# Will this change to a Trainium2 kernel pass its check?

The kernel runs 3 model parts in a row (bitnet, griffin, tinyllama) on the 8 cores of one Trainium2 chip. It is written with Tile and Bass and kept as a source tree under src/, which a build step joins into one file. The check builds it, runs it in the instruction-level simulator with the race detector on, and compares the outputs with a reference. The source before the change passes.

## The change

~~~diff
--- a/src/bitnet/attend.py
+++ b/src/bitnet/attend.py
@@ -11,13 +11,12 @@
     a, b = f.banks[2 * (head % 2)], f.banks[2 * (head % 2) + 1]
     return a[:, 0:128], a[:, 128:384], b[:64, 0:320]
 def project(f, m, w, s, head):
-    bank, halves = f.banks[4 + head % 2], (w.wq0, w.wq1, w.wq2, w.wq3)[2 * (head // 2) :][:2]
+    bank, wq = f.banks[4 + head % 2], (w.wq0, w.wq1, w.wq2, w.wq3)
     for k in range(20):
-        t = halves[k // 10]
-        at = 128 * (head % 2)
-        inst = f.nc.tensor.matmul(bank[:, :320], lhsT=t[:, k % 10, at : at + 128], rhs=m.hT[:, k, :], start=k == 0, stop=k == 19)
+        lhsT = wq[k // 5][:, k % 5, 128 * head : 128 * (head + 1)]
+        inst = f.nc.tensor.matmul(bank[:, :320], lhsT=lhsT, rhs=m.hT[:, k, :], start=k == 0, stop=k == 19)
     n = f.pe.up(inst)
-    s.finish(f.pe, n, *halves, m.hT, bank)
+    s.finish(f.pe, n, *wq, m.hT, bank)
     return n
 def score(f, m, s, head, rotated=0):
     nc, q = f.nc, (m.q0, m.q1)[head % 2]
--- a/src/bitnet/loads.py
+++ b/src/bitnet/loads.py
@@ -26,8 +26,7 @@
         parts = [(t[:, :, 128 * j : 128 * (j + 1)], s[rows, bass.ds(group * 128, 128)].rearrange("(k p) c -> p k c", p=128)) for j, s in enumerate((k, v))]
         loads.append((t, parts))
     for i, t in enumerate((w.wq0, w.wq1, w.wq2, w.wq3)):
-        rows = slice(1280 * (i % 2), 1280 * (i % 2 + 1))
-        loads.append((t, [(t[:], q[rows, bass.ds(group * 512 + 256 * (i // 2), 256)].rearrange("(k p) c -> p k c", p=128))]))
+        loads.append((t, [(t[:], q[640 * i : 640 * (i + 1), bass.ds(group * 512, 512)].rearrange("(k p) c -> p k c", p=128))]))
     return loads
 def columns(f, t, rows):
     pid, pair = f.ids.pid(f.nc.sync), f.ids.pair(f.nc.sync)
--- a/src/bitnet/plan.py
+++ b/src/bitnet/plan.py
@@ -64,7 +64,7 @@
     "wd3": ("tail", 18432, [128, 4, 384]),
 }
 for _i in range(4):
-    WEIGHTS[f"wq{_i}"] = ("front", 10240 + 5120 * _i, [128, 10, 256])
+    WEIGHTS[f"wq{_i}"] = ("front", 10240 + 5120 * _i, [128, 5, 512])
     WEIGHTS[f"wo{_i}"] = ("side", 3840 * _i, [128, 5, 384])
 for _j in range(3):
     WEIGHTS[f"wd{_j}"] = ("tail", 6144 * _j, [128, 8, 384])
--- a/src/common/stream.py
+++ b/src/common/stream.py
@@ -20,7 +20,12 @@
             s.finish(line, line.at, tensor)
             landed.append((line, line.at))
         return landed
-    def load(self, name, loads, engine=None):
+    def load(self, name, loads, engine=None, behind=()):
         with section(self.f, name) as s:
+            if behind:
+                sp = self.f.nc.sync
+                sp.keepalive_nop([sp.lower_ap(t[:]) for t in behind])
             self.issue(s, loads, engine=engine)
+            if behind:
+                s.finish(self.ring[(self.turn - 1) % RING], self.ring[(self.turn - 1) % RING].at, *behind)
 
--- a/src/schedule.py
+++ b/src/schedule.py
@@ -37,6 +37,7 @@
         griffin(f, b, g, gw, e, t, tw)
         tinyllama(f, e, t, tw)
 def bitnet(f, m, b, w, g, gw):
+    hidden, lower = bitnet_loads.gate_weights(f, w), bitnet_loads.down_weights(f, w)
     f.stream.load("bitnet_tokens", [vectors.first_load(f)] + bitnet_loads.tokens(f, m))
     tables.load_alone(f, tables.LOGS)
     f.stream.load("bitnet_tables", bitnet_loads.tables(f, m), engine=f.nc.scalar)
@@ -49,19 +50,20 @@
     mixed = [t[:] for t in (m.mixG0, m.mixG1, m.mixG2, m.mixG3)]
     mine = (m.mix0, m.mix1, m.mix2, m.mix3)
     with gather(f, mixed) as wire:
-        attend.first(f, m, w, bitnet_loads.own_columns(f, m) + [vectors.rest_load(f)] + bitnet_loads.out_weights(f, w))
-        f.stream.load("bitnet_hidden", bitnet_loads.gate_weights(f, w))
+        attend.first(f, m, w, bitnet_loads.own_columns(f, m) + [vectors.rest_load(f)] + bitnet_loads.out_weights(f, w) + hidden[:4])
         for i in (1, 2):
             attend.step(f, m, w, i)
             wire.send(mixed[i - 1], mine[i - 1][:], EACH)
         down.clear_repeats(f, w)
-        f.stream.load("bitnet_down", bitnet_loads.down_weights(f, w))
+        f.stream.load("behind_mix0", hidden[4:], behind=[m.mixG0])
         attend.last_softmaxes(f, m)
-        f.stream.load("griffin_branches", griffin_loads.branches(f, gw))
+        f.stream.load("behind_mix1", lower[:1], behind=[m.mixG1])
         for h in (2, 3):
             mix_out.early(f, m, w, h - 2)
             attend.last_values(f, m, h)
             wire.send(mixed[h], mine[h][:], EACH)
+            if h == 2:
+                f.stream.load("behind_mix2", lower[1:2], behind=[m.mixG2])
     lift.turn_own(f, m)
     vectors.turn(f, False)
     with gather(f, [b.zG0[:], b.zG1[:], b.zG2[:], b.stats[:]]) as wire:
@@ -73,7 +75,8 @@
     warm.wait(f, "z", 4)
     low, high = b.remG[:64, 1:9, :], b.remG[64:, 0:8, :]
     with gather(f, [b.hidG0[:], b.hidG1[:], b.hidG2[:], low, high]) as wire:
-        gate_up.run(f, b, w, griffin_loads.gate_r(f, gw) + griffin_loads.hidden(f, gw))
+        f.stream.load("behind_z", lower[2:] + griffin_loads.branches(f, gw), behind=[b.zG0, b.zG1, b.zG2])
+        gate_up.run(f, b, w, [])
         for landing, hid in ((b.hidG0, b.hid0), (b.hidG1, b.hid1), (b.hidG2, b.hid2)):
             wire.send(landing[:], hid[:], EACH)
         wire.send(low, b.rem[:64, :], EACH)
@@ -81,49 +84,56 @@
     prepare.run(f, g)
     warm.wait(f, "hid", 10)
     with gather(f, [g.xG0[:], g.xG1[:], g.stats[:]]) as wire:
-        down.run(f, b, w, g, griffin_loads.gate_i(f, gw) + griffin_loads.out(f, gw))
+        f.stream.load("behind_hid", griffin_loads.gate_r(f, gw) + griffin_loads.gate_i(f, gw), behind=[b.hidG0, b.hidG1, b.hidG2, b.remG])
+        down.run(f, b, w, g, [])
         wire.send(g.xG0[:], g.z0[:], EACH)
         wire.send(g.xG1[:], g.z1[:], EACH)
         wire.send(g.stats[:], g.row[:1, :], ROW)
 def griffin(f, b, g, w, e, t, tw):
-    k, v = tiny_loads.past(f, e)
+    k, _ = tiny_loads.past(f, e)
+    hidden, lower = griffin_loads.hidden(f, w), griffin_loads.down(f, w)
     warm.wait(f, "x0", 14, bank=6)
     with gather(f, [g.uG0[:], g.uG1[:]]) as wire:
-        branches.run(f, g, w, griffin_loads.down(f, w))
+        f.stream.load("behind_x0", griffin_loads.out(f, w) + hidden[:1], behind=[g.xG0, g.xG1])
+        branches.run(f, g, w, [])
         wire.send(g.uG0[:], g.u0[:], EACH)
         wire.send(g.uG1[:], g.u1[:], EACH)
     back = f.place("bitnet_back", hand_back.PLAN)
     hand_back.turn(f, b, back)
     warm.wait(f, "u", 14)
     with gather(f, [g.mG0[:], g.mG1[:]]) as wire:
-        gates.run(f, g, w, [k])
+        f.stream.load("behind_u", hidden[1:], behind=[g.uG0, g.uG1])
+        gates.run(f, g, w, [])
         wire.send(g.mG0[:], g.m0[:], EACH)
         wire.send(g.mG1[:], g.m1[:], EACH)
     tiny_prepare.mask(f, e)
     f.ids.read(f.nc.scalar)
     warm.wait(f, "m", 24)
     with gather(f, [g.zG0[:], g.zG1[:], g.stats[:]]) as wire:
+        f.stream.load("behind_m", lower[:1], behind=[g.mG0, g.mG1])
         griffin_mix_out.run(f, g, w, (b.y0, b.y1), [])
         wire.send(g.zG0[:], g.zb0[:], EACH)
         wire.send(g.zG1[:], g.zb1[:], EACH)
         wire.send(g.stats[:], g.row[:1, :], ROW)
-    tiny_prepare.turn_keys(f, e, (0, 1, 2), (0, 1, 2))
     own, shared = hand_back.landings(f)
     with gather(f, [own[:], shared[:]]) as wire:
         wire.send(own[:], back.own[:], WHOLE)
         wire.send(shared[:], back.shared[:], WHOLE)
     warm.wait(f, "z1", 18)
-    landings = [x[:] for x in (g.hidG0, g.hidG1, g.hidG2, g.hidG3)]
+    landings_of = [g.hidG0, g.hidG1, g.hidG2, g.hidG3]
+    landings = [x[:] for x in landings_of]
     with gather(f, landings) as wire:
-        griffin_gate_up.run(f, g, w, [v] + tiny_loads.keys_values(f, tw) + tiny_loads.queries(f, tw))
+        f.stream.load("behind_z1", lower[1:] + [k] + tiny_loads.keys_values(f, tw), behind=[g.zG0, g.zG1])
+        griffin_gate_up.run(f, g, w, [])
         for landing, hid in zip(landings, (g.hid0, g.hid1, g.hid2, g.hid3)):
             wire.send(landing, hid[:], EACH)
     hand_back.store(f, own, shared)
-    tiny_prepare.turn_keys(f, e, (3, 4, 5, 6), (1, 2, 3, 5))
+    tiny_prepare.turn_keys(f, e, (0, 1, 2, 3, 4, 5), (1, 2, 3, 5, 6, 7))
     tiny_prepare.rotation(f, t)
-    warm.wait(f, "hid2", 18)
+    warm.wait(f, "hid2", 12)
     with gather(f, [t.xG[:], e.stats[:]]) as wire:
-        griffin_down.run(f, g, w, e, tiny_loads.out(f, tw))
+        f.stream.load("behind_hid2", tiny_loads.queries(f, tw), behind=landings_of)
+        griffin_down.run(f, g, w, e, [])
         wire.send(t.xG[:], e.z[:], "R p j t -> S p R j t")
         wire.send(e.stats[:], e.row[:1, :], ROW)
     residual.turn(f, g, e)
@@ -132,11 +142,12 @@
     with gather(f, [own[:]]) as wire:
         griffin_back.turn(f, g, back)
         wire.send(own[:], back.own[:], WHOLE)
-    tiny_prepare.turn_keys(f, e, (7, 8, 9, 10, 11), (5, 6, 7, 5, 6))
+    tiny_prepare.turn_keys(f, e, (6, 7, 8, 9, 10, 11), (5, 6, 7, 5, 6, 7))
     warm.wait(f, "x3", 8)
     griffin_back.store(f, own)
 def tinyllama(f, e, t, w):
     t = t.__class__({**vars(t), **vars(e)})
+    f.stream.load("behind_x3", [tiny_loads.past(f, e)[1]] + tiny_loads.out(f, w), behind=[t.xG])
     qkv.run(f, t, w)
     with gather(f, [t.mixG[:]]) as wire:
         tiny_attend.run(f, t)
~~~

## Review

The diff adds a behind parameter to load in src/common/stream.py, with a keepalive_nop on nc.sync and a finish on self.ring[(self.turn - 1) % RING]. How do issue, ring and turn work in this file, and on which engines do the loads run?

~~~text
$ cat -n src/common/stream.py | sed -n '1,40p'
1	from src.common.lines import Line, section
2	RING = 8
3	class Stream:
4	    def __init__(self, f):
5	        self.f = f
6	        self.ring = [Line(f.tc, f"load{i}") for i in range(RING)]
7	        self.turn = 0
8	    def issue(self, s, loads, after=None, engine=None):
9	        landed = []
10	        engine = engine or self.f.nc.sync
11	        if after and loads:
12	            engine.wait_ge(after[0].sem, after[1])
13	        for tensor, parts in loads:
14	            line = self.ring[self.turn % RING]
15	            self.turn += 1
16	            if line.at:
17	                engine.wait_ge(line.sem, line.at)
18	            for out, src in parts:
19	                line.up(engine.dma_start(out=out, in_=src), 16)
20	            s.finish(line, line.at, tensor)
21	            landed.append((line, line.at))
22	        return landed
23	    def load(self, name, loads, engine=None):
24	        with section(self.f, name) as s:
25	            self.issue(s, loads, engine=engine)
~~~

Stream.issue waits on each ring line's previous count before reusing it, on nc.sync unless engine is passed, and calls s.finish with the tensor. Line and section come from src/common/lines.py by the import on line 1. What does finish do with the tensors, and what does section do at entry?

~~~text
$ cat -n src/common/lines.py | sed -n '1,70p'
1	from contextlib import contextmanager
2	class Line:
3	    def __init__(self, tc, name):
4	        self.sem, self.at = tc.alloc_semaphore(name), 0
5	    def up(self, inst, by=1):
6	        inst.then_inc(self.sem, by)
7	        self.at += by
8	        return self.at
9	class Section:
10	    def __init__(self):
11	        self.done = {}
12	    def finish(self, line, value, *tensors):
13	        self.done.setdefault((line.sem, value), []).extend(t[:] for t in tensors)
14	@contextmanager
15	def section(f, name):
16	    lines = f.engines + f.stream.ring
17	    for line in lines:
18	        line.at = 0
19	    s = Section()
20	    with f.tc.tile_critical(name=name, done=s.done):
21	        yield s
22	        for line in lines:
23	            if line.at:
24	                s.done.setdefault((line.sem, line.at), [])
~~~

Section.finish only records tensors under a semaphore and value handed to tile_critical as done, and section zeroes each line's count at entry. The diff passes gather landings such as m.mixG0 as behind within a gather; the gather helper is likely in src/common/exchange.py beside stream.py. When is a landing marked written, and does a behind load inside the with block wait for it?

~~~text
$ cat -n src/common/exchange.py | sed -n '1,60p'
1	from contextlib import contextmanager
2	GROUP = [list(range(8))]
3	class Wire:
4	    def __init__(self, cc):
5	        self.cc, self.sems = cc, iter(cc.sems)
6	    def send(self, landing, source, pattern):
7	        sem = next(self.sems)
8	        inc = self.cc.remote_dma_broadcast_einops(landing, source, remote_sem=sem, repeat=pattern)
9	        self.cc.wait_inc(sem, inc, acquire=[landing])
10	@contextmanager
11	def gather(f, landings):
12	    f.gathers += 1
13	    with f.tc.collective(replica_groups=GROUP, shared_outs=landings, sems=len(landings), stream=f.gathers % 2) as cc:
14	        yield Wire(cc)
~~~

exchange.py shows gather is tc.collective with the landings as shared_outs, and send ends with wait_inc acquiring the landing; whether a behind load waits for it is not shown there. In which files are the library's collective, wait_inc, tile_critical and keepalive_nop defined, and does a line there state the order for a landing?

~~~text
$ grep -rnE 'def (collective|wait_inc|tile_critical|keepalive_nop|lower_ap|remote_dma_broadcast_einops)|shared_outs|acquire=' lib/concourse
(library or docs, not printed)
~~~

The grep listed tile_critical in tile_rust.pyi line 849, but that line does not state the order for a landing; that stays open. The plan hunk moves wq to 5 by 512 and hidden[:4] enters attend.first. Which tiles share the front, side and tail bytes with wq and the gate weights in src/bitnet/plan.py?

~~~text
$ cat -n src/bitnet/plan.py | sed -n '1,80p'
1	from src.common.arena import F32
2	FRONT = {
3	    "x0": ("stem", 0, [128, 2560]),
4	    "x1": ("stem", 5120, [128, 2560]),
5	    "x2": ("stem", 10240, [128, 2560]),
6	    "hT": ("stem", 15360, [128, 20, 320]),
7	    "junk": ("work", 0, [128, 2560]),
8	    "cs": ("work", 5120, [128, 2, 3, 64]),
9	    "css": ("work", 6656, [128, 2, 3, 128]),
10	    "turns": ("work", 8192, [128, 2, 320]),
11	    "ss": ("work", 9472, [128, 4], F32),
12	    "rs": ("work", 9504, [128, 4], F32),
13	    "xo": ("work", 9536, [128, 3, 256]),
14	    "xs": ("work", 11072, [128, 2, 128]),
15	    "xT": ("work", 12736, [128, 800]),
16	    "k": ("pair", 5120, [128, 320]),
17	    "vT": ("pair", 5760, [128, 320]),
18	    "v": ("pair", 6400, [128, 3, 128]),
19	}
20	for _b in (0, 1):
21	    for _i, _n in enumerate(("swap", "t1", "t2", "q")):
22	        FRONT[f"{_n}{_b}"] = ("pair", 2560 * _b + 640 * _i, [128, 320])
23	    FRONT[f"p{_b}"] = ("pair", 7168 + 1408 * _b, [128, 704])
24	    FRONT[f"pT{_b}"] = ("pair", 9984 + 1152 * _b, [128, 576])
25	    FRONT[f"peak{_b}"] = ("pair", 14848 + 96 * _b, [128, 4], F32)
26	    FRONT[f"sum{_b}"] = ("pair", 14880 + 96 * _b, [128, 4], F32)
27	    FRONT[f"inv{_b}"] = ("pair", 14912 + 96 * _b, [128, 4], F32)
28	for _h in range(4):
29	    FRONT[f"mix{_h}"] = ("pair", 12288 + 640 * _h, [128, 320])
30	    FRONT[f"mixG{_h}"] = ("wide", 5120 * _h, [128, 8, 320])
31	BACK = {
32	    "x1": ("work", 0, [128, 800], F32),
33	    "z0": ("work", 3200, [128, 320]),
34	    "z1": ("work", 3840, [128, 320]),
35	    "z2": ("work", 4480, [128, 160]),
36	    "sq": ("work", 4800, [128, 800]),
37	    "rbc": ("work", 6400, [128, 320], F32),
38	    "rem": ("work", 9600, [128, 320]),
39	    "y0": ("work", 10240, [128, 320]),
40	    "y1": ("work", 10880, [128, 320]),
41	    "y2": ("work", 11520, [128, 160]),
42	    "stats": ("last", 16384, [8, 480], F32),
43	    "row": ("last", 18304, [8, 480], F32),
44	    "zG0": ("stem", 0, [128, 8, 320]),
45	    "zG1": ("stem", 5120, [128, 8, 320]),
46	    "zG2": ("stem", 10240, [128, 8, 160]),
47	    "remG": ("wide", 15360, [128, 9, 320]),
48	}
49	for _j in range(3):
50	    BACK[f"hid{_j}"] = ("work", 7680 + 640 * _j, [128, 320])
51	    BACK[f"hidG{_j}"] = ("wide", 5120 * _j, [128, 8, 320])
52	for _b in (0, 1):
53	    for _i, _n in enumerate(("g", "g2", "u")):
54	        BACK[f"{_n}{_b}"] = ("pair", 1280 * (3 * _b + _i), [128, 320], F32)
55	WEIGHTS = {
56	    "wkv0": ("front", 0, [128, 10, 256]),
57	    "wkv1": ("front", 5120, [128, 10, 256]),
58	    "wg0": ("deep", 0, [128, 8, 496]),
59	    "wu0": ("deep", 7936, [128, 8, 368]),
60	    "wg1": ("deep", 13824, [128, 8, 496]),
61	    "wu1": ("deep", 21760, [128, 8, 368]),
62	    "wg2": ("deep", 27648, [128, 4, 496]),
63	    "wu2": ("deep", 31616, [128, 4, 368]),
64	    "wd3": ("tail", 18432, [128, 4, 384]),
65	}
66	for _i in range(4):
67	    WEIGHTS[f"wq{_i}"] = ("front", 10240 + 5120 * _i, [128, 10, 256])
68	    WEIGHTS[f"wo{_i}"] = ("side", 3840 * _i, [128, 5, 384])
69	for _j in range(3):
70	    WEIGHTS[f"wd{_j}"] = ("tail", 6144 * _j, [128, 8, 384])
~~~

plan.py shows wq0 to wq3 keep 5120 bytes each, at front 10240 to 30720, gate weights sit in deep, down weights in tail, and mixG in wide shared with hidG and remG; region bases are not shown. Line 1 imports src/common/arena.py. Where do the regions begin, and does placing a tile wait for the earlier holder's bytes?

~~~text
$ cat -n src/common/arena.py | sed -n '1,80p'
1	from concourse import mybir
2	BF16, F32 = mybir.dt.bfloat16, mybir.dt.float32
3	BYTES = {BF16: 2, F32: 4}
4	SIZES = {
5	    "fix": 6144,
6	    "stem": 28160,
7	    "front": 32768,
8	    "work": 14336,
9	    "wide": 21120,
10	    "side": 16384,
11	    "pair": 16384,
12	    "deep": 34816,
13	    "tail": 21504,
14	    "last": 21184,
15	}
16	def _starts():
17	    out, at = {}, 0
18	    for zone, size in SIZES.items():
19	        out[zone] = at
20	        at += size
21	    return out, at
22	STARTS, TOTAL = _starts()
23	class Arena:
24	    def __init__(self, nc, stack):
25	        self.nc = nc
26	        self.base = (nc.sbuf_base + 31) // 32 * 32
27	        stack.enter_context(nc.sbuf_tensor("arena", [128, TOTAL + 32], mybir.dt.uint8))
28	        self.banks = [nc.alloc_psum_tensor(f"bank{i}", [128, 512], F32) for i in range(8)]
29	    def place(self, name, zone, at, shape, dtype=BF16):
30	        size = BYTES[dtype]
31	        for n in shape[1:]:
32	            size *= n
33	        assert at % 32 == 0 and at + size <= SIZES[zone], f"{name}: {at} + {size} is past the end of {zone}"
34	        return self.nc.alloc_sbuf_tensor_at(name, list(shape), dtype, offset=self.base + STARTS[zone] + at)
35	    def place_all(self, prefix, table):
36	        return Places({name: self.place(f"{prefix}_{name}", *row) for name, row in table.items()})
37	class Places:
38	    def __init__(self, tensors):
39	        self.__dict__.update(tensors)
40	def narrow(bank, cols):
41	    return bank[:, : cols // 2].bitcast(BF16)
~~~

arena.py lines 4 to 22 give every zone its own bytes, and place adds only a fixed offset with no wait, so overlap needs an equal zone name. The diff moves griffin branches, gates, out, hidden, down and tiny loads to earlier or later points. Which griffin and tinyllama tiles and weights share front, side, deep, tail, last, stem or wide?

~~~text
$ grep -rnE '\("(stem|wide|deep|tail|front|side|last)", ' src
src/griffin/plan.py:4:    "stats": ("last", 20160, [8, 256], F32),
src/griffin/plan.py:9:    "row": ("last", 18240, [8, 256], F32),
src/griffin/plan.py:24:    "branch": ("tail", 15360, [128, 2, 256], F32),
src/griffin/plan.py:25:    "keep": ("tail", 15360, [128, 2, 256], F32),
src/griffin/plan.py:26:    "rest": ("tail", 17408, [128, 2, 256], F32),
src/griffin/plan.py:27:    "open": ("tail", 19456, [128, 2, 256], F32),
src/griffin/plan.py:28:    "feed": ("wide", 16384, [128, 2, 256], F32),
src/griffin/plan.py:29:    "trail": ("wide", 18432, [128, 2, 256], F32),
src/griffin/plan.py:39:        PLAN[f"{_n}{_j}"] = ("tail", 15360 + 1024 * (3 * _j + _i), [128, 256], F32)
src/griffin/plan.py:42:    PLAN[f"hidG{_j}"] = ("wide", 4096 * _j, [128, 8, 256])
src/griffin/plan.py:44:    "wu": ("last", 0, 2, 256),
src/griffin/plan.py:45:    "wy": ("last", 8192, 2, 256),
src/griffin/plan.py:46:    "wr": ("stem", 19968, 2, 256),
src/griffin/plan.py:47:    "wi": ("stem", 0, 2, 256),
src/griffin/plan.py:48:    "wo": ("stem", 8192, 2, 256),
src/griffin/plan.py:49:    "wmg": ("front", 0, 2, 512),
src/griffin/plan.py:50:    "wmu": ("front", 16384, 2, 512),
src/griffin/plan.py:51:    "wmd": ("side", 0, 4, 256),
src/schedule.py:31:    m, b, w = f.place("front", FRONT), f.place("back", BACK), f.place("bitnet_w", WEIGHTS)
src/tinyllama/plan.py:7:    "sq": ("last", 19264, [128, 2, 48]),
src/tinyllama/plan.py:8:    "k": ("deep", 0, [128, 24, 320]),
src/tinyllama/plan.py:9:    "v": ("deep", 15360, [128, 24, 320]),
src/tinyllama/plan.py:10:    "kT": ("tail", 0, [128, 12, 640]),
src/tinyllama/plan.py:11:    "x": ("front", 14176, [64, 256]),
src/tinyllama/plan.py:14:    "xG": ("front", 0, [128, 8, 2, 48]),
src/tinyllama/plan.py:15:    "mixG": ("front", 1536, [128, 4, 8, 24]),
src/tinyllama/plan.py:16:    "yG": ("front", 3072, [64, 8, 256]),
src/tinyllama/plan.py:17:    "rbc": ("front", 7168, [128, 24], F32),
src/tinyllama/plan.py:18:    "qn": ("front", 7264, [128, 4, 24]),
src/tinyllama/plan.py:19:    "kvn": ("front", 7456, [128, 24]),
src/tinyllama/plan.py:20:    "q": ("front", 7520, [128, 6, 96]),
src/tinyllama/plan.py:21:    "k2": ("front", 8672, [128, 24]),
src/tinyllama/plan.py:22:    "v2": ("front", 8736, [24, 64]),
src/tinyllama/plan.py:23:    "p0": ("front", 8992, [128, 664]),
src/tinyllama/plan.py:24:    "p1": ("front", 10336, [128, 664]),
src/tinyllama/plan.py:25:    "pT": ("front", 11680, [128, 5, 192]),
src/tinyllama/plan.py:26:    "pTn": ("front", 13600, [24, 192]),
src/tinyllama/plan.py:27:    "mix": ("front", 13984, [128, 4, 24]),
src/tinyllama/plan.py:28:    "y": ("front", 14688, [64, 256]),
src/tinyllama/plan.py:29:    "part": ("front", 15200, [128, 8], F32),
(73 lines in all)
~~~

The grep shows griffin wu and wy in last, wr, wi and wo in stem, wmg and wmu in front, wmd in side, and tiny k and v in deep with kT in tail; 33 of 73 lines stayed unprinted, so tiny weights are open. The diff regroups tiny_prepare.turn_keys into two sets of six, the second with repeated banks. How does src/tinyllama/prepare.py order bank reuse?

~~~text
$ cat -n src/tinyllama/prepare.py | sed -n '1,60p'
1	from concourse import mybir
2	from src.common.arena import narrow
3	from src.common.consts import FAR
4	from src.common.lines import section
5	from src.common.vectors import col
6	OP = mybir.AluOpType
7	def mask(f, t):
8	    nc = f.nc
9	    with section(f, "tinyllama_mask") as s:
10	        n = f.pool.up(nc.gpsimd.memset(t.mask[:], 0.0))
11	        for i in (0, 1):
12	            view, base = t.mask[:, i, :], 128 * i
13	            nc.gpsimd.wait_ge(f.pool.sem, n)
14	            n = f.pool.up(nc.gpsimd.affine_select(out=view, in_=view, pattern=[[-8, 24]], compare_op=OP.is_ge, fill=FAR, base=base, channel_multiplier=1))
15	            nc.gpsimd.wait_ge(f.pool.sem, n)
16	            n = f.pool.up(nc.gpsimd.affine_select(out=view, in_=view, pattern=[[8, 24]], compare_op=OP.is_ge, fill=FAR, base=7 - base, channel_multiplier=-1))
17	        s.finish(f.pool, n, t.mask)
18	def rotation(f, t):
19	    nc = f.nc
20	    cos, sin = col(f, "tinyllama_cos"), col(f, "tinyllama_sin")
21	    rot, eye = (x[:].rearrange("p (b h e) -> p b h e", b=2, h=2) for x in (t.rot, f.consts.ident))
22	    with section(f, "tinyllama_rotation") as s:
23	        f.pool.up(nc.gpsimd.memset(t.q[:], 0.0))
24	        f.pool.up(nc.gpsimd.memset(t.total[:], 1.0))
25	        f.dve.up(nc.vector.tensor_scalar(out=rot[:, :, 1, :], in0=eye[:, :, 0, :], scalar1=sin, scalar2=None, op0=OP.mult))
26	        n = f.dve.up(nc.vector.tensor_scalar(out=rot[:, :, 0, :], in0=eye[:, :, 1, :], scalar1=sin, scalar2=-1.0, op0=OP.mult, op1=OP.mult))
27	        nc.vector.wait_ge(f.dve.sem, n)
28	        n = f.dve.up(nc.vector.scalar_tensor_tensor(out=t.rot[:], in0=f.consts.ident[:], scalar=cos, in1=t.rot[:], op0=OP.mult, op1=OP.add))
29	        s.finish(f.dve, n, t.rot, f.consts.ident, f.vectors.cols)
30	        s.finish(f.pool, f.pool.at, t.q, t.total)
31	def turn_keys(f, t, pairs, banks):
32	    nc, freed = f.nc, {}
33	    with section(f, f"tinyllama_keys{pairs[0]}") as s:
34	        for i, (pair, bank) in enumerate(zip(pairs, banks)):
35	            if bank in freed:
36	                nc.tensor.wait_ge(*freed[bank])
37	            view = narrow(f.banks[bank], 640)
38	            for j in range(5):
39	                for b in (0, 1):
40	                    inst = nc.tensor.transpose(view[64 * b : 64 * b + 64, 128 * j : 128 * (j + 1)], t.k[:, 2 * pair + b, 64 * j : 64 * (j + 1)], f.consts.ident[:])
41	            n = f.pe.up(inst)
42	            if i % 2:
43	                nc.vector.wait_ge(f.pe.sem, n)
44	                line, at = f.dve, f.dve.up(nc.vector.tensor_copy(out=t.kT[:, pair, :], in_=view))
45	            else:
46	                nc.scalar.wait_ge(f.pe.sem, n)
47	                line, at = f.act, f.act.up(nc.scalar.copy(out=t.kT[:, pair, :], in_=view))
48	            freed[bank] = (line.sem, at)
49	            s.finish(line, at, t.kT, f.banks[bank])
50	        s.finish(f.pe, n, t.k, f.consts.ident)
~~~

prepare.py lines 35 to 48 make the tensor engine wait on the drain of a repeated bank, so a repeat inside one set is ordered; across sets the release rests on finish at line 49. The attend hunk now finishes all four wq in project, and the schedule hunk puts hidden[:4] in the rides of attend.first. Which wq does attend.first wait for before each project, and how does it index its loads?

~~~text
$ cat -n src/bitnet/attend.py | sed -n '1,80p'
1	from concourse import mybir
2	from src.bitnet.config import SCALE, TILES
3	from src.bitnet.rope import rotate, turn_tables, values
4	from src.common.arena import narrow
5	from src.common.lines import section
6	from src.common.softmax import divide, exps, peaks, soften
7	OP = mybir.AluOpType
8	SPANS = (0, 128, 384)
9	TURNED = (0, 320, 512)
10	def score_rows(f, head):
11	    a, b = f.banks[2 * (head % 2)], f.banks[2 * (head % 2) + 1]
12	    return a[:, 0:128], a[:, 128:384], b[:64, 0:320]
13	def project(f, m, w, s, head):
14	    bank, halves = f.banks[4 + head % 2], (w.wq0, w.wq1, w.wq2, w.wq3)[2 * (head // 2) :][:2]
15	    for k in range(20):
16	        t = halves[k // 10]
17	        at = 128 * (head % 2)
18	        inst = f.nc.tensor.matmul(bank[:, :320], lhsT=t[:, k % 10, at : at + 128], rhs=m.hT[:, k, :], start=k == 0, stop=k == 19)
19	    n = f.pe.up(inst)
20	    s.finish(f.pe, n, *halves, m.hT, bank)
21	    return n
22	def score(f, m, s, head, rotated=0):
23	    nc, q = f.nc, (m.q0, m.q1)[head % 2]
24	    if rotated:
25	        nc.tensor.wait_ge(f.dve.sem, rotated)
26	    for (t0, n), out in zip(TILES, score_rows(f, head)):
27	        keys = t0 + n
28	        nc.tensor.matmul(out, lhsT=q[:, t0 : t0 + n], rhs=m.k[:, :keys], start=True, stop=False)
29	        inst = nc.tensor.matmul(out[:, t0:keys], lhsT=f.consts.ident[:n, :n], rhs=f.consts.causal[:n, :n], start=False, stop=True)
30	    n = f.pe.up(inst)
31	    s.finish(f.pe, n, q, m.k, f.consts.ident, f.consts.causal, f.banks[2 * (head % 2)], f.banks[2 * (head % 2) + 1])
32	def turn(f, m, s, head, soft=0):
33	    nc, p, pT = f.nc, (m.p0, m.p1)[head % 2], (m.pT0, m.pT1)[head % 2]
34	    if soft:
35	        nc.tensor.wait_ge(f.dve.sem, soft)
36	    view = narrow(f.banks[6], 576)
37	    for r, (r0, rn) in enumerate(TILES):
38	        for t in range(r, 3):
39	            t0, n = TILES[t]
40	            at = SPANS[t] + r0
41	            out = view[:rn, TURNED[r] + t0 - r0 : TURNED[r] + t0 - r0 + n]
42	            inst = nc.tensor.transpose(out, p[:n, at : at + rn], f.consts.ident[:n, :n])
43	    n = f.pe.up(inst)
44	    s.finish(f.pe, n, p, f.consts.ident)
45	    nc.scalar.wait_ge(f.pe.sem, n)
46	    f.act.up(nc.scalar.copy(out=pT[:, :512], in_=view[:, :512]))
47	    n = f.act.up(nc.scalar.copy(out=pT[:64, 512:576], in_=view[:64, 512:576]))
48	    s.finish(f.act, n, f.banks[6])
49	    return n
50	def mix(f, m, s, head, turned):
51	    nc, pT, bank, out = f.nc, (m.pT0, m.pT1)[head % 2], f.banks[7], (m.mix0, m.mix1, m.mix2, m.mix3)[head]
52	    nc.tensor.wait_ge(f.act.sem, turned)
53	    for r, (r0, rn) in enumerate(TILES):
54	        span = 320 - r0
55	        inst = nc.tensor.matmul(bank[:, r0:320], lhsT=m.v[:rn, r, :], rhs=pT[:rn, TURNED[r] : TURNED[r] + span], start=r == 0, stop=r == 2)
56	    n = f.pe.up(inst)
57	    s.finish(f.pe, n, pT, m.v)
58	    nc.vector.wait_ge(f.pe.sem, n)
59	    n = f.dve.up(nc.vector.tensor_copy(out=out[:], in_=bank[:, :320]))
60	    s.finish(f.dve, n, out, bank)
61	def bufs(m, head):
62	    return ((m.swap0, m.t10, m.t20, m.q0), (m.swap1, m.t11, m.t21, m.q1))[head % 2]
63	def softmax_of(f, m, head):
64	    p, peak, total, inv = ((m.p0, m.peak0, m.sum0, m.inv0), (m.p1, m.peak1, m.sum1, m.inv1))[head % 2]
65	    groups = [(n, 0, [(r, p[:n, at : at + r.shape[1]])]) for r, at, (_, n) in zip(score_rows(f, head), SPANS, TILES)]
66	    return groups, peak, total, inv, [p, *f.banks[2 * (head % 2) : 2 * (head % 2) + 2]]
67	def first(f, m, w, rides):
68	    with section(f, "bitnet_attend0") as s:
69	        made = turn_tables(f, m, s)
70	        free = rotate(f, m, s, f.banks[3], *bufs(m, 1)[:3], m.k, tables=made, scale=SCALE)
71	        ready = project(f, m, w, s, 0)
72	        f.stream.issue(s, rides)
73	        values(f, m, s)
74	        rotated = rotate(f, m, s, f.banks[4], *bufs(m, 0), ready=ready)
75	        ready = project(f, m, w, s, 1)
76	        score(f, m, s, 0, rotated)
77	        rotate(f, m, s, f.banks[5], *bufs(m, 1), ready=ready, free=free)
78	def step(f, m, w, i):
79	    with section(f, f"bitnet_attend{i}") as s:
80	        ready = project(f, m, w, s, i + 1)
~~~

attend.py line 72 issues the rides after project, discards the returned list, so no index of loads is at stake; lines shown hold no wait on wq inside the section. stream.py in the diff makes nc.sync run keepalive_nop on lowered landings. Where does the library use that instruction, and does a line there say what it demands of unwritten bytes?

~~~text
$ grep -rnE 'keepalive_nop|[Kk]eep_?alive' lib/concourse
(library or docs, not printed)
~~~

The grep pointed to lib/concourse/tile.py line 898, which builds a keepalive_nop on gpsimd over lowered access patterns, and to the stub in bass_primitives_rust.pyi line 177; it did not say what the instruction demands. What does the code around tile.py line 898 use it for, and how are a collective's landings held and waited for there?

~~~text
$ cat -n lib/concourse/tile.py | sed -n '852,931p'
(library or docs, not printed)
~~~

tile.py lines 895 to 899 (_hold_writers) emit a keepalive_nop on gpsimd over the given access patterns, if there are any, and lines 876 to 878 pass the acquired patterns to a kept wait; behaviour on unwritten bytes was not shown. From the diff's behind list with b.remG, the early building of load lists and the wq split: where does src touch remG, wq, ids and clear_repeats?

~~~text
$ grep -rnE 'remG|wq[0-3{]|ids\.(pid|pair|read|group)|def (pid|pair|read|group|clear_repeats|gate_weights|down_weights|past|issue)|stream\.issue|clear_repeats' src
src/griffin/gates.py:14:                f.stream.issue(s, rides, after=(f.pe, f.pe.up(inst)))
src/griffin/down.py:18:                    f.stream.issue(s, rides, after=(f.pe, f.pe.up(inst)))
src/griffin/mix_out.py:14:                f.stream.issue(s, rides, after=(f.pe, f.pe.up(inst)))
src/griffin/branches.py:17:                f.stream.issue(s, rides, after=(f.pe, f.pe.up(inst)))
src/griffin/gate_up.py:16:                f.stream.issue(s, rides, after=(f.pe, f.pe.up(inst)))
src/schedule.py:45:    f.ids.read(f.nc.tensor, f.nc.vector)
src/schedule.py:57:        down.clear_repeats(f, w)
src/schedule.py:74:    low, high = b.remG[:64, 1:9, :], b.remG[64:, 0:8, :]
src/schedule.py:103:    f.ids.read(f.nc.scalar)
src/common/ids.py:4:    def read(self, *engines):
src/common/ids.py:7:    def pid(self, engine):
src/common/ids.py:14:    def pair(self, engine):
src/common/stream.py:8:    def issue(self, s, loads, after=None, engine=None):
src/common/vectors.py:22:        pid, pair = f.ids.pid(f.nc.sync), f.ids.pair(f.nc.sync)
src/tinyllama/plan.py:36:    "wq0": ("last", 0, [128, 8, 512]),
src/tinyllama/plan.py:37:    "wq1": ("last", 8192, [128, 8, 512]),
src/tinyllama/loads.py:1:def past(f, t):
src/tinyllama/loads.py:8:    return [(t, [(t[:], halves[i])]) for i, t in enumerate((w.wq0, w.wq1))]
src/tinyllama/qkv.py:13:            project(f, f.banks[0][:, TOKENS * j : TOKENS * (j + 1)], (w.wq0, w.wq1), j, t)
src/tinyllama/qkv.py:18:        s.finish(f.pe, f.pe.at, w.wq0, w.wq1, w.wkv, t.xG, t.stats, c.ones32)
src/bitnet/down.py:8:def clear_repeats(f, w):
src/bitnet/down.py:18:            x = (b.hidG0, b.hidG1, b.hidG2)[i][:, k, :] if i < 3 else b.remG[:, 2 * k + 1, :]
src/bitnet/down.py:30:                    f.stream.issue(s, rides, after=(f.pe, f.pe.up(inst)))
src/bitnet/down.py:32:        s.finish(f.pe, f.pe.at, w.wd0, w.wd1, w.wd2, w.wd3, b.hidG0, b.hidG1, b.hidG2, b.remG)
src/bitnet/mix_out.py:23:        f.stream.issue(s, rides, after=(f.pe, ready[0]))
src/bitnet/plan.py:47:    "remG": ("wide", 15360, [128, 9, 320]),
src/bitnet/plan.py:67:    WEIGHTS[f"wq{_i}"] = ("front", 10240 + 5120 * _i, [128, 10, 256])
src/bitnet/loads.py:14:    pid, pair, half = f.ids.pid(sp), f.ids.pair(sp), f.ids.half(sp)
src/bitnet/loads.py:21:    group = f.ids.pid(f.nc.sync) % GROUPS
src/bitnet/loads.py:28:    for i, t in enumerate((w.wq0, w.wq1, w.wq2, w.wq3)):
src/bitnet/loads.py:33:    pid, pair = f.ids.pid(f.nc.sync), f.ids.pair(f.nc.sync)
src/bitnet/loads.py:40:def gate_weights(f, w):
src/bitnet/loads.py:47:def down_weights(f, w):
src/bitnet/attend.py:14:    bank, halves = f.banks[4 + head % 2], (w.wq0, w.wq1, w.wq2, w.wq3)[2 * (head // 2) :][:2]
src/bitnet/attend.py:72:        f.stream.issue(s, rides)
src/bitnet/gate_up.py:24:                f.stream.issue(s, rides, after=(f.pe, f.pe.up(inst)))
~~~

The last grep shows remG as a 9-row tile at wide 15360; down.py line 18 reads odd rows 1 to 7, which both landing slices defined in schedule.py line 74 cover, and line 32 already finishes the whole tile. It shows clear_repeats called at schedule.py line 57, not its body. Still open: keepalive_nop on remG's two unsent half rows, and the unprinted tiny plan rows. Does the changed kernel run clean?

## Verdict

1. The change splits wq into four row blocks and moves most weight loads behind arrived landings.
2. Layout: plan.py line 67 gives 10*256*2 = 5120 bytes per wq; 5*512*2 is equal. Load rows 640*i match k // 5 and k % 5, and attend.py line 20 finishes what is read.
3. Bytes: hidden[:4] lies in deep (plan.py lines 58 to 61), a zone apart in arena.py; no FRONT row names deep. Some moved griffin loads reuse stem, front and side bytes; their bitnet holders are likely past use. The zones of the tiny weights that out and keys_values load were not printed: open.
4. Ring: more than eight loads in a section reuse a line after stream.py line 17 waits for its full count, so no wait meets mixed increments. The landing's finish sits on the last load, behind the nop on nc.sync.
5. Queue: each behind load follows the send (exchange.py line 9 acquires) of its landing. The weights that a gather's senders need are issued before that nop, so a blocked nc.sync likely closes no cycle.
6. Banks: prepare.py lines 35, 36, 48 and 49 guard repeats.
7. Weighing most: the nop names all of remG, but two half rows lie outside both landing slices of schedule.py line 74. down.py line 18 skips those rows. The nop likely reads no data; weighed as open, it likely comes out harmless.

Forecast: passes.

## The check

~~~text
tile_stack_bitnet_griffin_tinyllama.py: 44 modules, 1657 lines
Relative error of output 0 in the simulator: 6.139e-03
Relative error of output 1 in the simulator: 7.780e-03
Relative error of output 2 in the simulator: 7.723e-03
1 passed
~~~

## What the pass rests on

The check passed, which settles the verdict but not its reason. attend.first now issues own_columns, rest_load, out_weights and four gate loads on eight ring lines, so stream.py line 17 may carry the reuse in that section. How many loads do own_columns, out_weights and gate_weights return in src/bitnet/loads.py?

~~~text
$ cat -n src/bitnet/loads.py | sed -n '10,58p'
10	        parts.append((m.cs[0:64, i, 2, :], f.ins[name][256:320, :]))
11	    return [(m.cs, parts)]
12	def own_columns(f, m):
13	    x, sp = f.ins["bitnet_x"], f.nc.sync
14	    pid, pair, half = f.ids.pid(sp), f.ids.pair(sp), f.ids.half(sp)
15	    own = x[:, bass.ds(pid * 256, 256)]
16	    parts = [(m.xo[:, 0:2, :], own[0:256, :].rearrange("(t p) c -> p t c", p=128)), (m.xo[0:64, 2, :], own[256:320, :])]
17	    cols = bass.ds(pair * 128 + 2048, 128)
18	    both = [(m.xs[:, 0, :], x[bass.ds(half * 160, 128), cols]), (m.xs[0:32, 1, :], x[bass.ds(half * 160 + 128, 32), cols])]
19	    return [(m.xo, parts), (m.xs, both)]
20	def heads(f, w):
21	    group = f.ids.pid(f.nc.sync) % GROUPS
22	    k, v, q = (f.ins[n] for n in ("bitnet_w_k", "bitnet_w_v", "bitnet_w_q"))
23	    loads = []
24	    for i, t in enumerate((w.wkv0, w.wkv1)):
25	        rows = slice(1280 * i, 1280 * (i + 1))
26	        parts = [(t[:, :, 128 * j : 128 * (j + 1)], s[rows, bass.ds(group * 128, 128)].rearrange("(k p) c -> p k c", p=128)) for j, s in enumerate((k, v))]
27	        loads.append((t, parts))
28	    for i, t in enumerate((w.wq0, w.wq1, w.wq2, w.wq3)):
29	        loads.append((t, [(t[:], q[640 * i : 640 * (i + 1), bass.ds(group * 512, 512)].rearrange("(k p) c -> p k c", p=128))]))
30	    return loads
31	def columns(f, t, rows):
32	    pid, pair = f.ids.pid(f.nc.sync), f.ids.pair(f.nc.sync)
33	    return [(t[:, :, 0:256], rows(bass.ds(pid * 256, 256))), (t[:, :, 256:384], rows(bass.ds(pair * 128 + 2048, 128)))]
34	def out_weights(f, w):
35	    src, loads = f.ins["bitnet_w_o"], []
36	    for h, t in enumerate((w.wo0, w.wo1, w.wo2, w.wo3)):
37	        loads.append((t, columns(f, t, lambda cols: src[:, cols].rearrange("(g h p) c -> h p g c", h=4, p=128)[h])))
38	    return loads
39	def gate_weights(f, w):
40	    loads = []
41	    for j, (a, b) in enumerate(((w.wg0, w.wu0), (w.wg1, w.wu1), (w.wg2, w.wu2))):
42	        rows = lambda src: src[0:2048, :].rearrange("(r j p) c -> j p r c", j=2, p=128)[j] if j < 2 else src[2048:2560, :].rearrange("(r p) c -> p r c", p=128)
43	        gate, up = rows(f.ins["bitnet_w_gate"]), rows(f.ins["bitnet_w_up"])
44	        loads += [(a, [(a[:, :, :SHARE], gate), (a[:, :, SHARE:], up[:, :, REST_AT:])]), (b, [(b[:], up[:, :, :REST_AT])])]
45	    return loads
46	def down_weights(f, w):
47	    src, loads = f.ins["bitnet_w_down"], []
48	    for j, t in enumerate((w.wd0, w.wd1, w.wd2)):
49	        skip = REPEATS if j == 2 else 0
50	        view = lambda cols: src[:, cols].rearrange("(r q) c -> q r c", q=SHARE)[CHUNK_AT[j] + skip : CHUNK_AT[j] + 128]
51	        loads.append((t, [(out[skip:], s) for out, s in columns(f, t, view)]))
52	    parts = []
53	    for odd in (0, 1):
54	        view = lambda cols: src[:, cols].rearrange("(s o q) c -> o q s c", o=2, q=SHARE)[odd][REST_AT:]
55	        parts += [(out[64 * odd : 64 * odd + 64], s) for out, s in columns(f, w.wd3, view)]
56	    return loads + [(w.wd3, parts)]
~~~

loads.py returns two loads from own_columns, four from out_weights and six from gate_weights, so attend.first rides grow from 2 + 1 + 4 = 7 to 11 with hidden[:4], past RING = 8. The wait at stream.py line 17 thus matters newly there. Where does the library name SemaphoreRace, and does a line there say when it is raised over several DMAs on one semaphore?

~~~text
$ grep -rnE 'SemaphoreRace|semaphore race' lib/concourse
(library or docs, not printed)
~~~

The grep pointed to race_detector.pyi line 42 and two other places, naming SemaphoreRace as a kind of RaceCondition; those lines did not show when it is raised for DMAs. From the count of 11 rides on 8 lines, the wait at stream.py line 17 is the one to take away. Does the detector report the mixed increments?

The change adds hidden[:4] to the rides of attend.first, which grow from 7 to 11 loads on a ring of 8 lines. The wait at src/common/stream.py line 17 holds the issuing engine, here nc.sync, until all DMAs of a line's earlier load in the same section have been counted, before the next load takes that line. Without it, increments of both loads mix on one semaphore, so the value handed to finish for the first tensor can be reached by the second load's increments. The kernel should fail with a semaphore race on a load line.

~~~diff
--- a/src/common/stream.py
+++ b/src/common/stream.py
@@ -13,8 +13,6 @@
         for tensor, parts in loads:
             line = self.ring[self.turn % RING]
             self.turn += 1
-            if line.at:
-                engine.wait_ge(line.sem, line.at)
             for out, src in parts:
                 line.up(engine.dma_start(out=out, in_=src), 16)
             s.finish(line, line.at, tensor)
~~~

The build likely succeeds and the simulator stops with SemaphoreRace on one of the load semaphores, likely in bitnet_attend0, where loads 9 to 11 take lines still in use by loads 1 to 3.

~~~text
tile_stack_bitnet_griffin_tinyllama.py: 44 modules, 1655 lines
E   concourse.bass_interp.WorkerRaceCondition: Worker process crashed during simulation: 1 (exit code 1), 2 (exit code 1), 3 (exit code 1), 4 (exit code 1), 5 (exit code 1), 6 (exit code 1), 7 (exit code 1), 8 (exit code 1)
E   Worker 1 raised bass_rust.SemaphoreRace: PE (I-4833) waits for semaphore $110 load5 >= 256, which can be met by SP (I-583) (incremented it to 48), SP (I-584) (incremented it to 64), SP (I-585) (incremented it to 80), SP (I-586) (incremented it to 96), SP (I-587) (incremented it to 112), SP (I-588) (incremented it to 128), SP (I-589) (incremented it to 144), SP (I-590) (incremented it to 160), SP (I-591) (incremented it to 176), SP (I-592) (incremented it to 192), SP (I-593) (incremented it to 208), SP (I-594) (incremented it to 224), SP (I-595) (incremented it to 240), SP (I-596) (incremented it to 256) and also by SP (I-584) (incremented it to 64), SP (I-585) (incremented it to 80), SP (I-586) (incremented it to 96), SP (I-587) (incremented it to 112), SP (I-588) (incremented it to 128), SP (I-589) (incremented it to 144), SP (I-590) (incremented it to 160), SP (I-591) (incremented it to 176), SP (I-592) (incremented it to 192), SP (I-593) (incremented it to 208), SP (I-594) (incremented it to 224), SP (I-595) (incremented it to 240), SP (I-596) (incremented it to 256), SP (I-61
E   (The other workers' errors are in this exception's `raised`, and on stderr.)
1 failed
~~~

## Why

In src/schedule.py the change adds hidden[:4] to the rides of attend.first, which grow from 7 to 11 loads on the eight lines of RING in src/common/stream.py. Line 17 there makes the issuing engine wait for a line's earlier count before another load of the same section takes the line. With that wait removed from every section, the run raised SemaphoreRace: PE waited for load5 >= 256, which different sets of SP increments could meet. The message names no section, so it does not by itself place the race in bitnet_attend0. The runs do not isolate the landing-gated loads, the wq split or the nop on remG. In these runs the kernel passed with the wait for a ring line's earlier count in place, and the changed kernel failed with a semaphore race without it.

Read before the verdict: src/common/stream.py:1-40, src/common/lines.py:1-70, src/common/exchange.py:1-60, src/bitnet/plan.py:1-80, src/common/arena.py:1-80, src/tinyllama/prepare.py:1-60, src/bitnet/attend.py:1-80, lib/concourse/tile.py:852-931.
